# Will this change to a Trainium2 kernel pass its check?

The kernel runs 3 model parts in a row (qformer, siglip, santa) on the 8 cores of one Trainium2 chip. It is written with Tile and Bass and kept as a source tree under src/, which a build step joins into one file. The check builds it, runs it in the instruction-level simulator with the race detector on, and compares the outputs with a reference. The source before the change passes.

## The change

~~~diff
--- a/src/common/setup.py
+++ b/src/common/setup.py
@@ -20,15 +20,20 @@
         for view, source in qformer_load.first_vectors(k, k.stack):
             act.dma_start(out=view, in_=source).then_inc(k.setup_sem, 16)
         k.pid = sp.partition_id()
-        first, *others = qformer_load.own_vectors(k, p, k.stack, half)
-        for view, source in others:
-            sp.dma_start(out=view, in_=source).then_inc(k.setup_sem, 16)
+        parts = qformer_load.own_vectors(k, p, k.stack, half)
+        weights = qformer_load.own_weights(k, p)
+        for i, (t, view, source) in enumerate(weights):
+            if i == 2:
+                for v, x in parts:
+                    sp.dma_start(out=v, in_=x).then_inc(k.setup_sem, 16)
+            sp.dma_start(out=view, in_=source).then_inc(k.w_sems[i], 16)
+            s.counted(k.w_sems[i], 16, t)
         s.counted(k.setup_sem, 16 * len(k.stack.parts), k.stack.raw)
         c.fill(k, s)
         heads.zeros(k, s, p)
         s.pool.settle()
         s.pool.did(nc.gpsimd.memset(k.stack3.raw[:], 0.0))
-    return first
+        qformer_load.later_vectors(k, p, k.stack2)
 def more_vectors(k, name, queue, sem, stack, extra=()):
     parts = [*stack.parts, *[x for _, *xs in extra for x in xs]]
     with Section(k, name) as s:
--- a/src/common/vectors.py
+++ b/src/common/vectors.py
@@ -5,13 +5,16 @@
         self.rows, self.used, self.at, self.parts = rows, 0, {}, []
         self.raw = put(name + "_raw", [rows, 128], dtype)
         self.cols = put(name + "_cols", [128, rows], F32)
-    def add(self, name, src, rows, width=128, start=0, same_rows=False):
-        if not same_rows:
-            self.at[name] = (self.used, rows)
-            self.used += rows
-        r0 = self.at[name][0]
+    def add(self, name, src, rows, width=128, start=0, spread=None):
+        if name not in self.at:
+            n = 4 if spread else rows
+            self.at[name] = (self.used, n)
+            self.used += n
+        first, step = spread or (0, 1)
+        r0 = self.at[name][0] + first
         assert self.used <= self.rows, name
-        self.parts.append((self.raw[r0 : r0 + rows, start : start + width], src.rearrange("(r w) -> r w", w=width)))
+        out = self.raw[r0 : r0 + step * (rows - 1) + 1 : step, start : start + width]
+        self.parts.append((out, src.rearrange("(r w) -> r w", w=width)))
     def turn(self, k, s, bank):
         ps = k.arena.bank(bank, BF)[:, 0 : self.rows]
         a = s.pe.did(k.nc.tensor.transpose(ps, self.raw[:], k.consts.ident[0 : self.rows, 0 : self.rows]))
--- a/src/qformer/cross_attention.py
+++ b/src/qformer/cross_attention.py
@@ -3,12 +3,13 @@
 from src.qformer import heads
 from src.qformer.config import SCALE
 from src.qformer.plan import CROSS
+def queries(k, s, p):
+    ps = k.arena.bank(3)[:, 0:256]
+    a = s.pe.did(chain(k.nc, ps, [(p.w_cq[:, j, :], blocks_of(p.x_all[0], 32, j)) for j in range(6)]))
+    heads.queries(k, s, p, ps, a, "q_b_cq", 1)
 def run(k, s, p):
-    ps = k.arena.bank(5)[:, 0:256]
-    a = s.pe.did(chain(k.nc, ps, [(p.w_cq[:, j, :], blocks_of(p.x_all[0], 32, j)) for j in range(6)]))
-    marks = heads.queries(k, s, p, ps, a, "q_b_cq", 1)
     kT = p.kT[:].rearrange("p r c -> p (r c)")
-    units = [(p.qz[:, u, :], kT, marks[u]) for u in range(3)]
+    units = [(p.qz[:, u, :], kT, []) for u in range(3)]
     a = attend(k, s, units, 8, (heads.whole(lambda t: p.v[:, t, :]), []), SCALE, CROSS, k.attn.views(3, 8), heads.finish(k, s, p))
     s.hand(p.mix_give, a)
 
--- a/src/qformer/inputs.py
+++ b/src/qformer/inputs.py
@@ -8,9 +8,8 @@
     for g, (rows, tokens, slots) in enumerate(((96, slice(0, 12), slice(0, 8)), (80, slice(12, 32), slice(0, 4)), (80, slice(12, 32), slice(4, 8)))):
         ps, ins = turn_blocks(k, [p.x_nat[g][:, 128 * j : 128 * j + 128] for j in range(6)], g, rows)
         a = s.pe.did(ins)
-        line, copy = (s.act, nc.scalar.copy) if g == 1 else (s.dve, nc.vector.tensor_copy)
-        line.wait(a)
-        marks.append(line.did(copy(xT[:, :, slots, tokens], ps.rearrange("p j (c i) -> p j c i", c=slots.stop - slots.start))))
+        s.dve.wait(a)
+        marks.append(s.dve.did(nc.vector.tensor_copy(xT[:, :, slots, tokens], ps.rearrange("p j (c i) -> p j c i", c=slots.stop - slots.start))))
     return marks
 def turn_own(k, s, p, bank):
     ps, ins = turn_blocks(k, [p.x_own[:, 128 * j : 128 * j + 128] for j in range(6)], bank, 32)
--- a/src/qformer/layer.py
+++ b/src/qformer/layer.py
@@ -17,39 +17,56 @@
             line.wait(a)
         b = heads.mask_bias(k, s, p, "q_b_q", 0)
         s.act.wait(b)
-        self_attention.run(k, s, p, self_attention.project(k, s, p, marks), lambda s: memory.turn(k, s, p, a))
+        self_attention.run(k, s, p, self_attention.project(k, s, p, marks))
+        warm(k, 4)
     k.x.scatter("mix0", p.mix_got[0][:], p.mix_give[:])
 def first_out(k, p):
     with Section(k, "q_out0") as s:
-        k.norm.meet(s, p.r, p.x_give, p.xb)
+        k.norm.meet(s, p.r, p.x_give, p.xb, p.memT)
         s.pe.meet(p.w_o, 0, 1, 2)
         own = inputs.turn_own(k, s, p, 3)
+        a = memory.turn(k, s, p)
+        s.pe.wait(a)
         keys = lambda b, *tiles: memory.keys(k, s, p, b, tiles)
-        keys(0, 0, 1)
         ps, a = project(k, s, lambda c: p.w_o[:, c, :], lambda c: p.mix_got[0][:, c, :], 8, 6, 0)
         marks = []
         def rest(s):
+            marks.append(keys(0, 2, 3))
             memory.keys_out(k, s, p, 0, marks[-1])
-            memory.keys_out(k, s, p, 1, keys(1, 0, 1, 2, 3))
-        fill = [lambda s: keys(0, 2), lambda s: marks.append(keys(0, 3)), rest]
+            marks.append(keys(1, 0, 1, 2, 3))
+        fill = [lambda s: keys(0, 0), lambda s: keys(0, 1), rest]
         residual.close(k, s, p, ps, (a, own), ("q_g_a", "q_b_a", None), fill)
+        memory.keys_out(k, s, p, 1, marks[-1])
     k.x.gather("x0", p.x_all[0][:], p.x_give[:].rearrange("p j t -> p (j t)"))
     k.x.scatter("k", p.kT[:], p.k_give[:])
-def values(k, p):
-    with Section(k, "q_values") as s:
+def cross_half(k, p):
+    with Section(k, "q_cross_q") as s:
+        s.pe.meet(p.w_cq, *MEMORY)
         a = k.stack2.turn(k, s, 4)
         s.dve.wait(a)
         s.dve.did(k.nc.vector.tensor_tensor(p.xb[:], p.xb[:], k.wide("q_b_co", 32), ALU.add))
         s.pool.wait(a)
-        heads.mask_bias(k, s, p, "q_b_cq", 1)
-        memory.values(k, s, p)
+        a = heads.mask_bias(k, s, p, "q_b_cq", 1)
+        s.act.wait(a)
+        memory.values(k, s, p, 0)
+        cross_attention.queries(k, s, p)
+        memory.values(k, s, p, 1)
     k.x.scatter("v", p.v[:], p.v_give[:])
-def cross_half(k, p):
     with Section(k, "q_cross") as s:
-        k.attn.meet(s, p.mix_give, p.qz)
-        s.pe.meet(p.w_cq, p.kT, *CROSS.banks())
+        k.attn.meet(s, p.mix_give)
+        s.pe.meet(p.kT, *CROSS.banks())
         cross_attention.run(k, s, p)
     k.x.scatter("mix1", p.mix_got[1][:], p.mix_give[:])
+def second_out(k, p):
+    with Section(k, "q_out1") as s:
+        k.norm.meet(s, p.r, p.x_give, p.xb)
+        s.pe.meet(p.w_co, 0, 1, 2)
+        warm(k, 8)
+        ps, a = project(k, s, lambda c: p.w_co[:, c, :], lambda c: p.mix_got[1][:, c, :], 8, 6, 0)
+        fill = [lambda s: warm(k, 2), lambda s: warm(k, 3), lambda s: warm(k, 14)]
+        residual.close(k, s, p, ps, (a,), ("q_g_c", "q_b_c", "q_b_down"), fill)
+        k.nc.scalar.preload_act_table_set("gelu_apprx_tanh_and_others")
+    k.x.gather("x1", p.x_all[1][:], p.x_give[:].rearrange("p j t -> p (j t)"))
 def ffn(k, p, beside):
     with Section(k, "q_ffn") as s:
         beside(s)
@@ -63,16 +80,6 @@
         k.stack3.turn(k, s, 6)
         warm(k, 12)
     k.x.scatter("y", p.y_got[:], p.y_give[:])
-def second_out(k, p):
-    with Section(k, "q_out1") as s:
-        k.norm.meet(s, p.r, p.x_give, p.xb)
-        s.pe.meet(p.w_co, 0, 1, 2)
-        warm(k, 8)
-        ps, a = project(k, s, lambda c: p.w_co[:, c, :], lambda c: p.mix_got[1][:, c, :], 8, 6, 0)
-        fill = [lambda s: warm(k, 2), lambda s: warm(k, 3), lambda s: warm(k, 14)]
-        residual.close(k, s, p, ps, (a,), ("q_g_c", "q_b_c", "q_b_down"), fill)
-        k.nc.scalar.preload_act_table_set("gelu_apprx_tanh_and_others")
-    k.x.gather("x1", p.x_all[1][:], p.x_give[:].rearrange("p j t -> p (j t)"))
 def close(k, s, p):
     k.norm.meet(s, p.r, p.y0T)
     s.pe.meet(*range(5))
--- a/src/qformer/load.py
+++ b/src/qformer/load.py
@@ -8,12 +8,15 @@
         stack.add("q_" + n, k.ins["qformer_" + n][:], 6)
     return list(stack.parts)
 def own_vectors(k, p, stack, half):
-    own = own_columns(k.pid)
-    n = len(stack.parts)
+    own, n = own_columns(k.pid), len(stack.parts)
     for name in ("b_k", "b_q"):
         stack.add("q_" + name, k.ins["qformer_" + name][own], 1)
     stack.add("mask", half[k.pid, :], 1)
-    return [(p.row_v[:], k.ins["qformer_b_v"][own].unsqueeze(0)), *stack.parts[n:]]
+    return stack.parts[n:]
+def own_weights(k, p):
+    own = own_columns(k.pid)
+    parts = [(t, t[:], blocks(k, n)[:, :, own]) for n, t in (("w_k", p.w_k), ("w_q", p.w_q), ("w_v", p.w_v))]
+    return [*parts, (p.row_v, p.row_v[:], k.ins["qformer_b_v"][own].unsqueeze(0))]
 def later_vectors(k, p, stack):
     i = k.ins
     stack.add("q_b_cq", i["qformer_b_cq"][own_columns(k.pid)], 1)
@@ -25,28 +28,23 @@
     st.load(p.rows, (p.rows[:, 0:768], row("b_ck")), (p.rows[:, 768:1536], row("b_cv")))
 def tokens(k, p):
     return [(t[:], k.ins["qformer_x"][lo:hi, :]) for t, (lo, hi) in zip(p.x_nat, ((0, 96), (96, 176), (176, 256)))]
-def first(k, p, st, row_v):
-    x, own = k.ins["qformer_x"], own_columns(k.pid)
-    for n, t in (("w_q", p.w_q), ("w_v", p.w_v)):
-        st.load(t, (t[:], blocks(k, n)[:, :, own]))
-    st.load(p.row_v, row_v)
+def first(k, p, st):
+    x = k.ins["qformer_x"]
+    st.load(p.x_own, (p.x_own[0:12, :], x[bass.ds(k.pid * 12, 12), :]), (p.x_own[12:32, :], x[bass.ds(k.pid * 20 + 96, 20), :]))
     st.load(p.mem_nat, (p.mem_nat[:], k.ins["qformer_mem"][:, :]))
-    st.load(p.x_own, (p.x_own[0:12, :], x[bass.ds(k.pid * 12, 12), :]), (p.x_own[12:32, :], x[bass.ds(k.pid * 20 + 96, 20), :]))
     memory_rows(k, p, st)
     out_weights(k, "w_o", p.w_o, st)
 def out_weights(k, name, t, st):
     src = k.ins["qformer_" + name].rearrange("(j r) c -> r j c", r=192)
     st.load(t, *[(t[:, e::2, :], src[64 * e : 64 * e + 128, :, :]) for e in range(2)])
-def keys(k, p, st):
-    for half, t in enumerate(p.w_ck):
-        st.load(t, (t[:], blocks(k, "w_ck")[:, :, 384 * half : 384 * half + 384]))
-    st.load(p.w_cq, (p.w_cq[:], blocks(k, "w_cq")[:, :, own_columns(k.pid)]))
-def values(k, p, st):
-    for half, t in enumerate(p.w_cv):
-        st.load(t, (t[:], blocks(k, "w_cv")[:, :, 384 * half : 384 * half + 384]))
+def memory(k, p, st):
+    for name, pair in (("w_ck", p.w_ck), ("w_cv", p.w_cv)):
+        for half, t in enumerate(pair):
+            st.load(t, (t[:], blocks(k, name)[:, :, 384 * half : 384 * half + 384]))
+        if name == "w_ck":
+            st.load(p.w_cq, (p.w_cq[:], blocks(k, "w_cq")[:, :, own_columns(k.pid)]))
 def late(k, p, st):
     out_weights(k, "w_co", p.w_co, st)
     st.load(p.w_up, (p.w_up[:], blocks(k, "w_up")))
-def down_weights(k, p, st):
     st.load(p.w_down, (p.w_down[:], blocks(k, "w_down")))
 
--- a/src/qformer/memory.py
+++ b/src/qformer/memory.py
@@ -3,13 +3,13 @@
 from src.qformer.plan import MEMORY
 def starts(c):
     return c // 2 * 192 + c % 2 * 64
-def turn(k, s, p, free):
-    s.pe.wait(free)
-    for bank, (lo, hi) in ((MEMORY[0], (0, 8)), (7, (8, 11))):
+def turn(k, s, p):
+    for bank, (lo, hi) in zip(MEMORY, ((0, 8), (8, 11))):
         ps, ins = turn_blocks(k, [p.mem_nat[:, 128 * j : 128 * j + 128] for j in range(lo, hi)], bank, 128)
         a = s.pe.did(ins)
-        s.act.wait(a)
-        s.act.did(k.nc.scalar.copy(p.memT[:, lo:hi, :], ps))
+        s.dve.wait(a)
+        a = s.dve.did(k.nc.vector.tensor_copy(p.memT[:, lo:hi, :], ps))
+    return a
 def keys(k, s, p, b, tiles):
     nc, ps = k.nc, k.arena.bank(MEMORY[b])
     for t in tiles:
@@ -23,15 +23,13 @@
     ps = k.arena.bank(MEMORY[b])
     a = s.act.did(k.nc.scalar.copy(p.k_give[:, 4 * b : 4 * b + 4, :], ps.rearrange("p (s r) -> p s r", r=128)))
     s.hand(MEMORY[b], a)
-def values(k, s, p):
+def values(k, s, p, b):
     nc = k.nc
-    for b, bank in enumerate(MEMORY):
-        ps = k.arena.bank(bank)[:, 0:384]
-        chain(nc, ps, [(p.memT[:, j, :], p.w_cv[b][:, j, :]) for j in range(11)], stop=False)
-        a = s.pe.did(nc.tensor.matmul(ps, lhsT=k.consts.ones[0:1, :], rhs=p.rows[:, 768 + 384 * b : 1152 + 384 * b], start=False, stop=True))
-        give = p.v_give[:].rearrange("p (j e) c -> p j e c", e=2)
-        line, copy = (s.dve, nc.vector.tensor_copy) if b else (s.act, nc.scalar.copy)
-        line.wait(a)
-        for e in range(2):
-            line.did(copy(give[:, 2 * b : 2 * b + 2, e, :], ps.rearrange("p (j c) -> p j c", c=192)[:, :, 64 * e : 64 * e + 128]))
+    ps = k.arena.bank(MEMORY[b])[:, 0:384]
+    chain(nc, ps, [(p.memT[:, j, :], p.w_cv[b][:, j, :]) for j in range(11)], stop=False)
+    a = s.pe.did(nc.tensor.matmul(ps, lhsT=k.consts.ones[0:1, :], rhs=p.rows[:, 768 + 384 * b : 1152 + 384 * b], start=False, stop=True))
+    give = p.v_give[:].rearrange("p (j e) c -> p j e c", e=2)
+    s.act.wait(a)
+    for e in range(2):
+        s.act.did(nc.scalar.copy(give[:, 2 * b : 2 * b + 2, e, :], ps.rearrange("p (j c) -> p j c", c=192)[:, :, 64 * e : 64 * e + 128]))
 
--- a/src/qformer/self_attention.py
+++ b/src/qformer/self_attention.py
@@ -24,12 +24,12 @@
             act.wait(m)
             made.append(act.did(nc.scalar.copy(p.v_self[:], vps)))
     return keys, units, values, made
-def run(k, s, p, work, last):
+def run(k, s, p, work):
     keys, units, values, made = work
     values(0)
     units = [(p.qz[:, u, :], p.kT_self[:], [keys, *units[u]]) for u in range(3)]
     groups = heads.whole(lambda t: p.v_self[:, t, :])
-    fill = [lambda s: None, lambda s: values(1), lambda s: None, lambda s: None, last]
+    fill = [lambda s: None, lambda s: values(1)]
     a = attend(k, s, units, 2, (groups, made), SCALE, SELF, k.attn.views(3, 2), heads.finish(k, s, p), fill)
     s.hand(p.mix_give, a)
 
--- a/src/santa/plan.py
+++ b/src/santa/plan.py
@@ -1,7 +1,7 @@
 from src.common.arena import BF, F32
 class Plan:
     def __init__(self, m):
-        p = m.santa.put
+        p = m.early.again().put
         self.w_k, self.w_v = p("t_w_k", [128, 16, 128], BF), p("t_w_v", [128, 16, 128], BF)
         self.w_q, self.w_o = p("t_w_q", [128, 16, 256], BF), p("t_w_o", [128, 16, 256], BF)
         p = m.kept.put
--- a/src/schedule.py
+++ b/src/schedule.py
@@ -28,7 +28,7 @@
         self.early = a.region("early", 42752)
         self.outs = a.region("outs", 24576)
         self.siglip = a.region("siglip", 29120)
-        self.santa = a.region("santa", 24576)
+        self.siglip_out = a.region("siglip_out", 20736)
         self.work = a.region("work", 62 * 1024)
         self.last = self.work.again(36 * 1024)
 class State:
@@ -46,6 +46,7 @@
         self.col, self.wide = columns.col, columns.wide
         self.stream, self.warm = Stream(self), Warm(put, BF)
         self.x_sems = [tc.alloc_semaphore(f"x{i}") for i in range(3)]
+        self.w_sems = [tc.alloc_semaphore(f"w{i}") for i in range(4)]
         self.y0_all = self.nc.dram_tensor("y0_all", [256, 768], BF)
         self.y1_all = self.nc.dram_tensor("y1_all", [256, 1152], BF)
         self.w_rest = self.nc.dram_tensor("w_rest", [128, 1152], BF)
@@ -69,42 +70,39 @@
     p, s, t = QformerPlan(m), SiglipPlan(m), SantaPlan(m)
     with tc.manual_schedule():
         k.x = Exchanges(k, NAMES, [*p.shared(), *s.shared(), *t.shared(), k.y0_all, k.y1_all])
-        row_v = setup(k, p)
-        st.load(p.w_k, (p.w_k[:], qformer_load.blocks(k, "w_k")[:, :, qformer_load.own_columns(k.pid)]))
-        qformer_load.first(k, p, st, row_v)
-        qformer_load.keys(k, p, st)
+        setup(k, p)
+        qformer_load.first(k, p, st)
+        qformer_load.memory(k, p, st)
         qformer.self_half(k, p)
-        more_vectors(k, "vectors2", k.nc.sync, k.vector_sems[0], k.stack2, qformer_load.later_vectors(k, p, k.stack2) or ())
-        qformer_load.values(k, p, st)
-        first_rows, last_rows = siglip_load.out_weights(k, s, st)
+        more_vectors(k, "vectors2", k.nc.sync, k.vector_sems[0], k.stack2)
+        siglip_load.out_rest(k, st)
         qformer.first_out(k, p)
-        qformer.values(k, p)
         st.after(p.x_all[0])
         qformer_load.late(k, p, st)
-        siglip_load.vectors(k, k.stack3)
-        more_vectors(k, "vectors3", k.nc.sync, k.vector_sems[1], k.stack3, santa_load.vectors(k, t, k.stack3))
-        siglip_load.out_rest(k, st)
+        siglip_load.loads(k, s, st)
         qformer.cross_half(k, p)
         st.after(p.mix_got[1])
-        qformer_load.down_weights(k, p, st)
-        siglip_load.loads(k, s, st)
+        siglip_load.out_weights(k, s, st, slice(0, 4))
         qformer.second_out(k, p)
         st.after(p.x_all[1])
-        siglip_load.up_weights(k, s, st)
+        extra = [*siglip_load.vectors(k, k.stack3), *santa_load.vectors(k, t, k.stack3)]
+        more_vectors(k, "vectors3", k.nc.sync, k.vector_sems[1], k.stack3, extra)
         qformer.ffn(k, p, lambda sec: pack(k, sec, s))
         st.after(p.y_got)
-        first_rows()
+        siglip_load.out_weights(k, s, st, slice(4, 8))
+        siglip_load.up_weights(k, s, st)
         between(k, p, s)
         st.after(s.x_all[0])
-        last_rows()
         siglip_load.down_weights(k, s, st)
-        santa_load.cache(k, "k_past", t.k_nat, st)
+        for name, tensor in (("k_past", t.k_nat), ("v_past", t.v_nat)):
+            santa_load.cache(k, name, tensor, st)
         siglip.attention(k, s)
+        st.after(s.mix_got)
+        santa_load.loads(k, t, st, ("w_k", "w_v"))
         siglip.out(k, s)
         santa.turn_keys(k, t)
         st.after(s.x_all[1])
-        santa_load.cache(k, "v_past", t.v_nat, st)
-        santa_load.loads(k, t, st, ("w_k", "w_v", "w_q", "w_o"))
+        santa_load.loads(k, t, st, ("w_q", "w_o"))
         siglip.ffn(k, s)
         last(k, s, t)
         store(k, k.outs[0], k.y0_all)
--- a/src/siglip/attention.py
+++ b/src/siglip/attention.py
@@ -12,7 +12,7 @@
     for i, bank in enumerate((4, 5, 6, 3)):
         ps = k.arena.bank(bank)[0:108, 0:256]
         a = pe.did(chain(nc, ps, [(p.w_qkv[:, j, i, :], blocks_of(p.x_all[0], 32, j)) for j in range(9)]))
-        bias = k.col(f"s_pack{i}", parts=108)
+        bias = k.col("s_pack", i, parts=108)
         if i % 2:
             s.act.wait(a)
             marks.append(s.act.did(nc.scalar.activation(p.qk[:, i, :], ps, ACT.Identity, bias=bias)))
--- a/src/siglip/load.py
+++ b/src/siglip/load.py
@@ -13,21 +13,20 @@
     src = k.ins["siglip_w_o"].rearrange("(r h d) c -> h r d c", r=8, h=2)
     out = k.w_rest.rearrange("(h r e) c -> h r e c", h=2, r=8)
     st.load(k.w_rest, *[(out[h], src[h, :, 64:72, :]) for h in range(2)], run=1152)
-def out_weights(k, p, st):
-    src = k.ins["siglip_w_o"].rearrange("(r h d) c -> r h d c", r=8, h=2)
-    block = lambda t, i, r: (t[:, i, :], src[r, :, 0:64, :])
-    return lambda: st.load(p.w_o[0], *[block(p.w_o[0], i, i) for i in range(4)], run=1152), lambda: st.load(
-        p.w_o[1], *[block(p.w_o[1], i, 4 + i) for i in range(4)], (p.w_o[1][:, 4, :], k.w_rest[:, :]), reads=[k.w_rest], run=1152)
+def out_weights(k, p, st, cores):
+    src = k.ins["siglip_w_o"].rearrange("(r h d) c -> h d r c", r=8, h=2)
+    t = p.w_o[cores.start // 4]
+    parts = [(t[64 * h : 64 * h + 64, 0:4, :], src[h, 0:64, cores, :]) for h in range(2)]
+    rest = [(t[:, 4, :], k.w_rest[:, :])] if cores.stop == 8 else []
+    st.load(t, *parts, *rest, reads=[k.w_rest] if rest else ())
 def vectors(k, stack):
     i = k.ins
     for n in ("g_a", "b_a", "b_o", "g_m", "b_m", "b_down"):
         stack.add("s_" + n, i["siglip_" + n][:], 9)
-    for h in range(2):
-        for e, n in enumerate(("b_q", "b_k")):
-            name = f"s_pack{2 * h + e}"
-            at = 36 * (2 * h + e)
-            stack.add(name, i["siglip_" + n][72 * h : 72 * h + 72], 1, 72)
-            stack.add(name, i["siglip_b_v"][at : at + 36], 1, 36, start=72, same_rows=True)
+    stack.add("s_pack", i["siglip_b_q"][:], 2, 72, spread=(0, 2))
+    stack.add("s_pack", i["siglip_b_k"][:], 2, 72, spread=(1, 2))
+    stack.add("s_pack", i["siglip_b_v"][:], 4, 36, start=72, spread=(0, 1))
     stack.add("s_b_up", i["siglip_b_up"][0:512], 4)
     stack.add("s_b_up4", i["siglip_b_up"][512:538], 1, 26)
+    return ()
 
--- a/src/siglip/plan.py
+++ b/src/siglip/plan.py
@@ -7,9 +7,9 @@
         self.w_qkv = p("s_w_qkv", [128, 9, 4, 108], BF)
         self.w_up = p("s_w_up", [128, 9, 538], BF)
         self.w_down = p("s_w_down", [128, 5, 1152], BF)
-        p = m.santa.again().put
+        p = m.early.again(24576).put
         self.w_raw = [p(f"s_raw_{n}", [128, 9, 144], BF) for n in ("q", "k", "v")]
-        p = m.early.again().put
+        p = m.siglip_out.put
         self.w_o = [p("s_w_o0", [128, 4, 1152], BF), p("s_w_o1", [128, 5, 1152], BF)]
         p = m.kept.put
         self.y1T = p("s_y1T", [128, 9, 32], BF)
~~~

## Review

The diff deletes the region santa, adds siglip_out, and moves the santa weights, s_raw and s_w_o between regions. Which lines of src place tiles in early, outs, siglip, work and last, and define region and again?

~~~text
$ grep -rnE '\.again\(|\.region\(|def (region|again|put)|\.put$|\.(early|outs|siglip|santa|work|last|kept)\b' src
src/schedule.py:15:from src.santa import layer as santa
src/schedule.py:16:from src.santa import load as santa_load
src/schedule.py:17:from src.santa import residual as santa_residual
src/schedule.py:18:from src.santa.plan import Plan as SantaPlan
src/schedule.py:19:from src.siglip import layer as siglip
src/schedule.py:20:from src.siglip import load as siglip_load
src/schedule.py:21:from src.siglip import residual as siglip_residual
src/schedule.py:22:from src.siglip.pack import pack
src/schedule.py:23:from src.siglip.plan import Plan as SiglipPlan
src/schedule.py:27:        self.kept = a.region("kept", 25 * 1024)
src/schedule.py:28:        self.early = a.region("early", 42752)
src/schedule.py:29:        self.outs = a.region("outs", 24576)
src/schedule.py:30:        self.siglip = a.region("siglip", 29120)
src/schedule.py:31:        self.santa = a.region("santa", 24576)
src/schedule.py:32:        self.work = a.region("work", 62 * 1024)
src/schedule.py:33:        self.last = self.work.again(36 * 1024)
src/schedule.py:36:        self.tc, self.nc, self.ins, self.outs = tc, tc.nc, ins, outs
src/schedule.py:39:        put = m.kept.put
src/schedule.py:110:        store(k, k.outs[0], k.y0_all)
src/schedule.py:112:        store(k, k.outs[1], k.y1_all)
src/common/arena.py:23:    def region(self, name, size):
src/common/arena.py:34:    def put(self, name, shape, dtype):
src/common/arena.py:38:    def again(self, offset=0):
src/qformer/plan.py:8:        p = m.early.put
src/qformer/plan.py:13:        p = m.outs.put
src/qformer/plan.py:15:        p = m.kept.put
src/qformer/plan.py:18:        p = m.work.put
src/santa/layer.py:2:from src.santa import attention, keys, projections
src/santa/plan.py:4:        p = m.santa.put
src/santa/plan.py:7:        p = m.kept.put
src/santa/plan.py:9:        p = m.outs.again().put
src/santa/plan.py:12:        p = m.last.put
src/santa/attention.py:3:from src.santa.config import SCALE
src/santa/attention.py:4:from src.santa.keys import TILES
src/siglip/layer.py:7:from src.siglip import attention as heads
src/siglip/layer.py:8:from src.siglip import residual
src/siglip/layer.py:9:from src.siglip.config import FF_BLOCKS
src/siglip/layer.py:10:from src.siglip.plan import ATTEND
src/siglip/plan.py:6:        p = m.siglip.put
src/siglip/plan.py:10:        p = m.santa.again().put
(45 lines in all)
~~~

The grep listed the users: src/qformer/plan.py line 8 fills early, line 13 outs, line 18 work; src/santa/plan.py line 9 reuses outs; region and again are defined in src/common/arena.py, whose bodies it did not show. Which Q-Former tiles lie in early, where the diff now puts s_raw at 24576 and the santa weights at 0, and at which offsets?

~~~text
$ cat -n src/qformer/plan.py | sed -n '1,50p'
1	from src.common.arena import BF, F32
2	from src.common.attend import Rings
3	SELF = Rings(rows=(0, 1), shifted=(2, 3), sums=(5,), outputs=(4,))
4	CROSS = Rings(rows=(0, 1), shifted=(2, 3), sums=(5,), outputs=(4, 6))
5	MEMORY = (6, 5)
6	class Plan:
7	    def __init__(self, m):
8	        p = m.early.put
9	        self.x_nat = [p("x_nat0", [96, 768], BF), p("x_nat1", [80, 768], BF), p("x_nat2", [80, 768], BF)]
10	        self.x_own = p("x_own", [32, 768], BF)
11	        self.mem_nat = p("mem_nat", [128, 1408], BF)
12	        self.w_ck, self.w_cv = ([p(f"{n}{half}", [128, 11, 384], BF) for half in (0, 1)] for n in ("w_ck", "w_cv"))
13	        p = m.outs.put
14	        self.w_o, self.w_co = (p(n, [128, 8, 768], BF) for n in ("w_o", "w_co"))
15	        p = m.kept.put
16	        self.y0T = p("y0T", [128, 6, 32], BF)
17	        self.y0 = p("y0", [32, 768], BF)
18	        p = m.work.put
19	        self.w_q, self.w_k, self.w_v, self.w_cq = (p(n, [128, 6, 128], BF) for n in ("w_q", "w_k", "w_v", "w_cq"))
20	        self.w_up = p("w_up", [128, 6, 384], BF)
21	        self.w_down = p("w_down", [128, 3, 768], BF)
22	        self.xT = p("xT", [128, 6, 256], BF)
23	        self.memT = p("memT", [128, 11, 128], BF)
24	        self.row_v, self.rows = p("q_row_v", [1, 128], BF), p("q_rows", [1, 768 * 2], BF)
25	        self.masked_bias = p("masked_bias", [128, 2], F32)
26	        self.qz = p("qz", [128, 3, 128], BF)
27	        self.kT = p("kT", [128, 8, 128], BF)
28	        self.v = p("v", [128, 8, 128], BF)
29	        self.kT_self = p("kT_self", [128, 256], BF)
30	        self.v_self = p("v_self", [128, 2, 128], BF)
31	        self.k_give, self.v_give = p("k_give", [128, 8, 128], BF), p("v_give", [128, 8, 128], BF)
32	        self.mix_give = p("mix_give", [128, 8, 32], BF)
33	        self.mix_got = [p(f"mix_got{n}", [128, 8, 32], BF) for n in (0, 1)]
34	        self.xb = p("xb", [128, 6, 32], F32)
35	        self.r = p("r", [128, 6, 32], F32)
36	        self.x_give = p("x_give", [128, 6, 32], BF)
37	        self.x_all = [p(f"x_all{n}", [128, 8, 6 * 32], BF) for n in (0, 1)]
38	        self.hid = p("hid", [128, 3, 256], BF)
39	        self.y_give = p("y_give", [128, 8, 6 * 32], BF)
40	        self.y_got = p("y_got", [128, 8, 6 * 32], BF)
41	    def shared(self):
42	        return [self.kT, self.v, *self.mix_got, *self.x_all, self.y_got]
~~~

It showed the early tiles: 3x1536+1536+2816 = 8960, then w_ck0, w_ck1, w_cv0, w_cv1 of 11x384x2 = 8448 each, so w_ck1 covers 17408 to 25856 and w_cv0 25856 to 34304. The diff issues siglip_load.loads before cross_half runs memory.values on w_cv. Likely hazard: s_raw overwrites w_cv0. How does Stream order a load against earlier tenants?

~~~text
$ cat -n src/common/stream.py | sed -n '1,60p'
1	SLOTS = 8
2	RUN = 768
3	def chunks(n, run=RUN):
4	    parts = -(-n // run)
5	    cuts = [n * i // parts for i in range(parts + 1)]
6	    return [slice(a, b) for a, b in zip(cuts, cuts[1:])]
7	class Stream:
8	    def __init__(self, k):
9	        self.k, self.turn, self.gate = k, 0, None
10	        self.ring = [k.tc.alloc_semaphore(f"ring{i}") for i in range(SLOTS)]
11	    def load(self, tensor, *parts, reads=(), run=RUN):
12	        sem, nc = self.ring[self.turn % SLOTS], self.k.nc
13	        self.turn += 1
14	        gate, self.gate = self.gate, None
15	        tensors = [t[:] for t in (tensor, gate, *reads) if t is not None]
16	        pieces = [(v[..., c], x[..., c]) for v, x in parts for c in chunks(v.shape[-1], run)]
17	        with self.k.tc.tile_critical(name=f"load{self.turn}", done={(sem, 16 * len(pieces)): tensors}):
18	            if gate is not None:
19	                nc.sync.keepalive_nop([nc.sync.lower_ap(gate[:])])
20	            for view, source in pieces:
21	                nc.sync.dma_start(out=view, in_=source).then_inc(sem, 16)
22	    def after(self, buffer):
23	        self.gate = buffer
~~~

The earlier lines gave the early offsets by put order alone, while region and again in src/common/arena.py remain unread. Does again(24576) in the diff start its first put at byte 24576 of the same region, and does any size check or alias record limit it?

~~~text
$ cat -n src/common/arena.py | sed -n '1,60p'
1	from concourse import mybir
2	BF = mybir.dt.bfloat16
3	F32 = mybir.dt.float32
4	SIZE = {BF: 2, F32: 4}
5	SLAB = 206 * 1024
6	class Arena:
7	    def __init__(self, nc):
8	        self.nc = nc
9	        self.base = (nc.sbuf_base + 31) // 32 * 32
10	        self.slab = nc.alloc_sbuf_tensor("slab", [128, SLAB], mybir.dt.uint8)
11	        self.top = 0
12	        self.psum = [nc.alloc_psum_tensor(f"bank{i}", [128, 512], F32) for i in range(8)]
13	        self.tensors = {t.name: t for t in self.psum}
14	    def at(self, name, shape, dtype, offset):
15	        n = SIZE[dtype]
16	        for s in shape[1:]:
17	            n *= s
18	        end = offset + (n + 31) // 32 * 32
19	        assert end <= SLAB, f"{name} ends at {end}, past the slab"
20	        t = self.nc.alloc_sbuf_tensor_at(name, list(shape), dtype, offset=self.base + offset)
21	        self.tensors[t.name] = t
22	        return t, end
23	    def region(self, name, size):
24	        r = Region(self, name, self.top, size)
25	        self.top += size
26	        assert self.top <= SLAB, f"{name} ends at {self.top}"
27	        return r
28	    def bank(self, i, dtype=F32):
29	        ap = self.psum[i][:]
30	        return ap if dtype == F32 else ap.bitcast(dtype)
31	class Region:
32	    def __init__(self, arena, name, start, size):
33	        self.arena, self.name, self.start, self.size, self.top = arena, name, start, size, start
34	    def put(self, name, shape, dtype):
35	        t, self.top = self.arena.at(name, shape, dtype, self.top)
36	        assert self.top <= self.start + self.size, f"{name} ends at {self.top - self.start} of {self.size} in {self.name}"
37	        return t
38	    def again(self, offset=0):
39	        return Region(self.arena, self.name, self.start + offset, self.size - offset)
~~~

Stream issues each load on the nc.sync queue in a critical section, with a gate only where after was set; again(24576) starts at early start plus 24576 with no alias record in arena.py, so s_raw spans 24576 to 32352 and meets w_ck1 and w_cv0. Does siglip_load.loads, which the diff moves before cross_half, load s_raw, and which tiles first?

~~~text
$ cat -n src/siglip/load.py | sed -n '1,40p'
1	def blocks(k, name):
2	    return k.ins["siglip_" + name].rearrange("(j p) c -> p j c", p=128)
3	def loads(k, p, st):
4	    for t, name in zip(p.w_raw, ("w_q", "w_k", "w_v")):
5	        st.load(t, (t[:], blocks(k, name)))
6	def up_weights(k, p, st):
7	    st.load(p.w_up, (p.w_up[:], blocks(k, "w_up")))
8	def down_weights(k, p, st):
9	    src = k.ins["siglip_w_down"]
10	    whole = src[0:512, :].rearrange("(j p) c -> p j c", p=128)
11	    st.load(p.w_down, (p.w_down[:, 0:4, :], whole), (p.w_down[0:26, 4, :], src[512:538, :]))
12	def out_rest(k, st):
13	    src = k.ins["siglip_w_o"].rearrange("(r h d) c -> h r d c", r=8, h=2)
14	    out = k.w_rest.rearrange("(h r e) c -> h r e c", h=2, r=8)
15	    st.load(k.w_rest, *[(out[h], src[h, :, 64:72, :]) for h in range(2)], run=1152)
16	def out_weights(k, p, st):
17	    src = k.ins["siglip_w_o"].rearrange("(r h d) c -> r h d c", r=8, h=2)
18	    block = lambda t, i, r: (t[:, i, :], src[r, :, 0:64, :])
19	    return lambda: st.load(p.w_o[0], *[block(p.w_o[0], i, i) for i in range(4)], run=1152), lambda: st.load(
20	        p.w_o[1], *[block(p.w_o[1], i, 4 + i) for i in range(4)], (p.w_o[1][:, 4, :], k.w_rest[:, :]), reads=[k.w_rest], run=1152)
21	def vectors(k, stack):
22	    i = k.ins
23	    for n in ("g_a", "b_a", "b_o", "g_m", "b_m", "b_down"):
24	        stack.add("s_" + n, i["siglip_" + n][:], 9)
25	    for h in range(2):
26	        for e, n in enumerate(("b_q", "b_k")):
27	            name = f"s_pack{2 * h + e}"
28	            at = 36 * (2 * h + e)
29	            stack.add(name, i["siglip_" + n][72 * h : 72 * h + 72], 1, 72)
30	            stack.add(name, i["siglip_b_v"][at : at + 36], 1, 36, start=72, same_rows=True)
31	    stack.add("s_b_up", i["siglip_b_up"][0:512], 4)
32	    stack.add("s_b_up4", i["siglip_b_up"][512:538], 1, 26)
~~~

siglip_load.loads loads s_raw for w_q, w_k and w_v, ungated after late; by the diff it stands before q_cross_q reads w_cv. Open: whether memory.values waits for s_raw or is only reordered past it. Which src lines define Section, its meet, hand and wait handling, and every tile_critical that declares reads or writes?

~~~text
$ grep -rnE 'class |tile_critical|def (meet|hand|settle|counted|did|wait)\b|keepalive_nop|tile_release|release|alias' src/common
src/common/norm.py:6:class Norm:
src/common/norm.py:10:    def meet(self, s, *more):
src/common/warm.py:2:class Warm:
src/common/arena.py:6:class Arena:
src/common/arena.py:31:class Region:
src/common/lines.py:2:class Line:
src/common/lines.py:5:    def did(self, ins):
src/common/lines.py:9:    def wait(self, *marks):
src/common/lines.py:12:    def meet(self, *tensors):
src/common/lines.py:15:    def settle(self):
src/common/lines.py:18:class Section:
src/common/lines.py:25:    def hand(self, tensor, *marks):
src/common/lines.py:30:    def counted(self, sem, total, *tensors):
src/common/lines.py:34:        self.guard = self.k.tc.tile_critical(name=self.name, done=self.done)
src/common/stream.py:7:class Stream:
src/common/stream.py:17:        with self.k.tc.tile_critical(name=f"load{self.turn}", done={(sem, 16 * len(pieces)): tensors}):
src/common/stream.py:19:                nc.sync.keepalive_nop([nc.sync.lower_ap(gate[:])])
src/common/consts.py:4:class Consts:
src/common/vectors.py:3:class Stack:
src/common/vectors.py:20:class Columns:
src/common/exchange.py:2:class Exchanges:
src/common/attend.py:6:class Rings:
src/common/attend.py:86:class Scratch:
src/common/attend.py:91:    def meet(self, s, *more):
~~~

The grep pointed to src/common/lines.py, where Section, meet, hand and counted stand. How does a Section declare reads and writes and its done counts?

~~~text
$ cat -n src/common/lines.py | sed -n '1,60p'
1	import re
2	class Line:
3	    def __init__(self, engine, sem, psum):
4	        self.engine, self.sem, self.psum, self.n = engine, sem, psum, 0
5	    def did(self, ins):
6	        ins.then_inc(self.sem, 1)
7	        self.n += 1
8	        return self, self.n
9	    def wait(self, *marks):
10	        for line, n in marks:
11	            self.engine.wait_ge(line.sem, n)
12	    def meet(self, *tensors):
13	        tensors = [self.psum[t] if isinstance(t, int) else t for t in tensors]
14	        self.engine.clobber_nop([self.engine.lower_ap(t[:]) for t in tensors])
15	    def settle(self):
16	        if self.n:
17	            self.engine.wait_ge(self.sem, self.n)
18	class Section:
19	    def __init__(self, k, name):
20	        self.k, self.name, self.done, self.handed = k, name, {}, set()
21	        nc, psum = k.nc, k.arena.psum
22	        engines = {"pe": nc.tensor, "act": nc.scalar, "dve": nc.vector, "pool": nc.gpsimd}
23	        self.pe, self.act, self.dve, self.pool = (Line(e, k.sems[n], psum) for n, e in engines.items())
24	        self.lines = self.pe, self.act, self.dve, self.pool
25	    def hand(self, tensor, *marks):
26	        tensor = self.k.arena.psum[tensor] if isinstance(tensor, int) else tensor
27	        for line, n in marks:
28	            self.done.setdefault((line.sem, n), []).append(tensor[:])
29	        self.handed.add(tensor.name)
30	    def counted(self, sem, total, *tensors):
31	        self.done[(sem, total)] = [t[:] for t in tensors]
32	        self.handed.update(t.name for t in tensors)
33	    def __enter__(self):
34	        self.guard = self.k.tc.tile_critical(name=self.name, done=self.done)
35	        self.guard.__enter__()
36	        return self
37	    def __exit__(self, kind, value, trace):
38	        if kind is None:
39	            tensors = self.k.arena.tensors
40	            for line in self.lines:
41	                if not line.n:
42	                    continue
43	                body = " ".join(str(i) for i in self.k.nc.cur_bb.bb.instructions if str(i.engine) == str(line.engine.engine))
44	                named = dict.fromkeys(re.findall(r"sym_ap\(([^)]*)\)", body))
45	                rest = [tensors[n][:] for n in named if n in tensors and n not in self.handed]
46	                self.done.setdefault((line.sem, line.n), []).extend(rest)
47	        return self.guard.__exit__(kind, value, trace)
~~~

For each of its four lines that counted, Section on exit adds to done, under the line's last count, the arena tensors that this engine's instructions name and that were not handed over. Open: whether Tile compares byte ranges across differently named tensors, and what it or the simulator does with a read of bytes that a later-named tile has overwritten. Which lib lines treat overlap or such reads?

~~~text
$ grep -rnE 'overlap|overwritten|another tensor|stale|uninit|unwritten|clobber_nop|owner' lib/concourse
(library or docs, not printed)
~~~

The lib grep pointed to an overlaps method in tile_rust.pyi line 941, but did not answer how differently named tensors at one address are treated. Do the docs pages state whether Tile orders them by bytes?

~~~text
$ grep -rnE 'same bytes|alias|another tensor|overlapp|alloc_sbuf_tensor_at|now belong|last wrote|clobber_nop|raw tensor|uninitiali|unwritten' docs
(library or docs, not printed)
~~~

The docs grep answered the ordering question: docs/trainium-docs/programming-models/02-tile.md line 154 says of two tensors that alloc_sbuf_tensor_at placed on shared bytes under different names that Tile orders accesses to them like overlapping ones to a single tensor, in ordinary code and where a body begins or ends. What do lines 140 to 182 add on edges and waits?

~~~text
$ cat -n docs/trainium-docs/programming-models/02-tile.md | sed -n '140,182p'
(library or docs, not printed)
~~~

Lines 153 and 154, on sections with done=, bear on it: a body's access to a tensor comes after prior work on that tensor, and at the borders of a body two such aliases are ordered as if they were one, so values would likely wait for s_raw rather than run before it. Other points remain open: the diff cuts the self-attention fill to two entries and drops the qz marks. How does attend use fill?

~~~text
$ grep -rnE 'fill|def queries|masked_bias|marks|def mask_bias|qz' src
src/common/norm.py:20:def layer_norm(k, s, x, ready, own, twice, width, eps, gain, bank, fill=()):
src/common/norm.py:28:    fill, near = list(fill), x
src/common/norm.py:37:    if fill:
src/common/norm.py:38:        fill.pop(0)(s)
src/common/norm.py:49:    if fill:
src/common/norm.py:50:        fill.pop(0)(s)
src/common/norm.py:57:    if fill:
src/common/norm.py:58:        fill.pop(0)(s)
src/common/lines.py:9:    def wait(self, *marks):
src/common/lines.py:10:        for line, n in marks:
src/common/lines.py:25:    def hand(self, tensor, *marks):
src/common/lines.py:27:        for line, n in marks:
src/common/setup.py:27:        c.fill(k, s)
src/common/consts.py:15:    def fill(self, k, s):
src/common/ffn.py:6:    marks = []
src/common/ffn.py:10:            pe.wait(marks[m - len(banks)])
src/common/ffn.py:13:        marks.append(act.did(nc.scalar.activation(hid[0:n, m, :], ps, ACT.Gelu_apprx_tanh, bias=bias(m))))
src/common/ffn.py:14:    return marks
src/common/ffn.py:18:    marks = []
src/common/ffn.py:23:            pe.wait(marks[i - len(banks)])
src/common/ffn.py:33:        marks.append(line.did(copy(out[:, j : j + n, :, :], ps.rearrange("p (j s t) -> p j s t", j=n, t=32))))
src/common/ffn.py:34:    return marks
src/common/attend.py:11:def attend(k, s, units, tiles, values, scale, rings, scratch, finish, fill=()):
src/common/attend.py:17:    groups, value_marks = values
src/common/attend.py:18:    fill, read, turned, exped, freed, summed = list(fill), [], [], [], [], []
src/common/attend.py:69:        pe.wait(*value_marks)
src/common/attend.py:79:        if fill:
src/common/attend.py:80:            fill.pop(0)(s)
src/qformer/self_attention.py:30:    units = [(p.qz[:, u, :], p.kT_self[:], [keys, *units[u]]) for u in range(3)]
src/qformer/self_attention.py:32:    fill = [lambda s: None, lambda s: values(1), lambda s: None, lambda s: None, last]
src/qformer/self_attention.py:33:    a = attend(k, s, units, 2, (groups, made), SCALE, SELF, k.attn.views(3, 2), heads.finish(k, s, p), fill)
src/qformer/layer.py:14:        marks = inputs.turn_x(k, s, p)
src/qformer/layer.py:20:        self_attention.run(k, s, p, self_attention.project(k, s, p, marks), lambda s: memory.turn(k, s, p, a))
src/qformer/layer.py:30:        marks = []
src/qformer/layer.py:32:            memory.keys_out(k, s, p, 0, marks[-1])
src/qformer/layer.py:34:        fill = [lambda s: keys(0, 2), lambda s: marks.append(keys(0, 3)), rest]
src/qformer/layer.py:35:        residual.close(k, s, p, ps, (a, own), ("q_g_a", "q_b_a", None), fill)
src/qformer/layer.py:49:        k.attn.meet(s, p.mix_give, p.qz)
src/qformer/layer.py:59:        marks = up(k, s, p.w_up, lambda j: blocks_of(p.x_all[1], 32, j), 6, BLOCKS, lambda m: k.col("q_b_up", m), p.hid, (0, 1, 2))
src/qformer/layer.py:60:        marks = down(k, s, p.w_down, p.hid, marks, 6, BLOCKS, p.y_give, (3, 4, 5))
(81 lines in all)
~~~

Fill is popped only while nonempty at src/common/attend.py lines 79 to 80 and src/common/norm.py, so a shorter list is safe; the lines did not show queries or mask_bias. In src/qformer/heads.py, which engines read masked_bias and write qz, given that the diff has just s.act wait for mask_bias?

~~~text
$ cat -n src/qformer/heads.py | sed -n '1,60p'
1	from concourse import mybir
2	ALU = mybir.AluOpType
3	ACT = mybir.ActivationFunctionType
4	def queries(k, s, p, ps, ready, name, which):
5	    nc, act, dve, col, m = k.nc, s.act, s.dve, k.col, k.col("mask")
6	    low, up = slice(0, 64), slice(64, 128)
7	    dve.wait(ready)
8	    a = dve.did(nc.vector.tensor_scalar(p.qz[low, 0, :], ps[low, 0:128], col(name, parts=64), None, ALU.add))
9	    act.wait(ready)
10	    b = act.did(nc.scalar.activation(p.qz[up, 1, :], ps[up, 128:256], ACT.Identity, bias=col(name, parts=64, start=64)))
11	    c = dve.did(nc.vector.tensor_scalar(p.qz[low, 2, :], ps[low, 128:256], col(name, parts=64), m[low, :], ALU.add, ALU.mult))
12	    bias = p.masked_bias[up, which : which + 1]
13	    d = act.did(nc.scalar.activation(p.qz[up, 2, :], ps[up, 0:128], ACT.Identity, bias=bias, scale=m[up, :]))
14	    return [a], [b], [c, d]
15	def zeros(k, s, p):
16	    for rows, u in ((slice(64, 128), 0), (slice(0, 64), 1)):
17	        s.pool.settle()
18	        s.pool.did(k.nc.gpsimd.memset(p.qz[rows, u, :], 0.0))
19	def mask_bias(k, s, p, name, which):
20	    s.pool.settle()
21	    return s.pool.did(k.nc.gpsimd.tensor_tensor(p.masked_bias[:, which : which + 1], k.col(name), k.col("mask"), ALU.mult))
22	def whole(value):
23	    return lambda u: [(slice(0, 128), slice(0, 128), value)]
24	def finish(k, s, p):
25	    nc, dve, m = k.nc, s.dve, k.col("mask")
26	    g = p.mix_give[:].rearrange("p s t -> p (s t)")
27	    def run(u, o, r, marks):
28	        dve.wait(*marks)
29	        if u < 2:
30	            rows = slice(64 * u, 64 * u + 64)
31	            return dve.did(nc.vector.tensor_tensor(g[rows, 128 * u : 128 * u + 128], o[rows, 0:128], r[rows, :], ALU.mult))
32	        for rows, cols in ((slice(0, 64), slice(128, 256)), (slice(64, 128), slice(0, 128))):
33	            a = dve.did(nc.vector.scalar_tensor_tensor(g[rows, cols], o[rows, 0:128], m[rows, :], r[rows, :], ALU.mult, ALU.mult))
34	        return a
35	    return run
~~~

heads.py answered it: queries reads masked_bias just on act at lines 12 to 13, and the diff makes act wait for mask_bias, so that hazard closes. The w_cv0 overlap stays as the one likely to fire. What does the check report for memory.values reading w_cv0 after the s_raw loads?

## Verdict

1. The change puts s_raw into early at 24576 instead of the santa region, and issues siglip_load.loads before cross_half; it also moves memory.values from the section q_values, ahead of the late loads, into q_cross_q, behind them.
2. Placement (src/qformer/plan.py lines 9-12, src/common/arena.py lines 34-39): 3x1536 + 1536 + 2816 = 8960, then four tiles of 11x384x2 = 8448. w_cv0 covers 25856 to 34304. s_raw is three tiles of 9x144x2 = 2592, covering 24576 to 32352. They share 25856 to 32352.
3. Before, s_raw lay in santa, apart from w_cv0, and values ran earlier than those loads. Now the program order is load w_cv0, load s_raw (src/siglip/load.py lines 3-5), read w_cv0.
4. The loads and q_cross_q are sections with done=, so by the Tile page, lines 153-154, values likely waits for the s_raw DMAs and then reads their bytes as w_cv0. No race or compile refusal follows from this; the order itself is wrong.
5. Closed: the regions add up to 25600 + 42752 + 24576 + 29120 + 20736 + 63488 = 206272, below 210944. The shorter fill is safe (src/common/attend.py lines 79-80). masked_bias in queries is read by act alone, which now waits for it (src/qformer/heads.py lines 12-13).
6. Open: spread in Stack.add against k.col, and the w_sems counts, were not followed to the end; both weigh less. The s_raw overlap weighs most and likely fires as a bad read.

Forecast: bad read.

## The check

~~~text
tile_stack_qformer_siglip_santa.py: 42 modules, 1377 lines
E   concourse.bass_interp.WorkerFailure: Worker process crashed during simulation: 2 (exit code 1), 3 (exit code 1), 4 (exit code 1), 5 (exit code 1), 6 (exit code 1), 7 (exit code 1), 8 (exit code 1)
E   Worker 2 raised RuntimeError: Attempt to read data for sbuf tensor timed_kernel/w_cv0_121 (id: 34) accessed memory that's potentially conflicting with
E     - timed_kernel/s_raw_q_159 (debug: Some(OpDebugInfo(OpDebugInfoData { op_name: None, tensorizer_id: None, filename: Some("tile_stack_qformer_siglip_santa.py"), lineno: Some(23), bass_funcname: Some("common_arena__Arena.at"), kernel_name: Some("test_tile_stack_qformer_siglip_santa:timed_kernel"), 
E    [len(self.mem_ids) = 112]
E   caused by RuntimeError: in instruction I-741: OpDebugInfo(OpDebugInfoData { op_name: None, tensorizer_id: None, filename: Some("tile_stack_qformer_siglip_santa.py"), lineno: Some(47), bass_funcname: Some("common_matmul__chain"), kernel_name: Some("test_tile_stack_qformer_siglip_santa:timed_kernel"), 
E   (The other workers' errors are in this exception's `raised`, and on stderr.)
1 failed
~~~

## Finding the cause

The check answered: a chain in worker 2 read w_cv0 on bytes last written as s_raw_q. A cure could move s_raw to early bytes that no later Q-Former code reads. Which src lines read or load w_raw, x_nat, x_own, mem_nat and w_ck, and the santa weights that share early?

~~~text
$ grep -rnE 'w_raw|x_nat|x_own|mem_nat|w_ck|early|t\.w_[kvqo]|siglip_load\.loads|memory\.(turn|keys|values)|"w_k", "w_v"|pack\(' src
src/schedule.py:28:        self.early = a.region("early", 42752)
src/schedule.py:82:        siglip_load.loads(k, s, st)
src/schedule.py:90:        qformer.ffn(k, p, lambda sec: pack(k, sec, s))
src/schedule.py:101:        santa_load.loads(k, t, st, ("w_k", "w_v"))
src/common/setup.py:9:        for t, sem, (view, source) in zip(p.x_nat, k.x_sems, qformer_load.tokens(k, p)):
src/qformer/layer.py:28:        a = memory.turn(k, s, p)
src/qformer/layer.py:30:        keys = lambda b, *tiles: memory.keys(k, s, p, b, tiles)
src/qformer/layer.py:35:            memory.keys_out(k, s, p, 0, marks[-1])
src/qformer/layer.py:39:        memory.keys_out(k, s, p, 1, marks[-1])
src/qformer/layer.py:51:        memory.values(k, s, p, 0)
src/qformer/layer.py:53:        memory.values(k, s, p, 1)
src/qformer/inputs.py:9:        ps, ins = turn_blocks(k, [p.x_nat[g][:, 128 * j : 128 * j + 128] for j in range(6)], g, rows)
src/qformer/inputs.py:15:    ps, ins = turn_blocks(k, [p.x_own[:, 128 * j : 128 * j + 128] for j in range(6)], bank, 32)
src/qformer/plan.py:8:        p = m.early.put
src/qformer/plan.py:9:        self.x_nat = [p("x_nat0", [96, 768], BF), p("x_nat1", [80, 768], BF), p("x_nat2", [80, 768], BF)]
src/qformer/plan.py:10:        self.x_own = p("x_own", [32, 768], BF)
src/qformer/plan.py:11:        self.mem_nat = p("mem_nat", [128, 1408], BF)
src/qformer/plan.py:12:        self.w_ck, self.w_cv = ([p(f"{n}{half}", [128, 11, 384], BF) for half in (0, 1)] for n in ("w_ck", "w_cv"))
src/qformer/plan.py:19:        self.w_q, self.w_k, self.w_v, self.w_cq = (p(n, [128, 6, 128], BF) for n in ("w_q", "w_k", "w_v", "w_cq"))
src/qformer/memory.py:8:        ps, ins = turn_blocks(k, [p.mem_nat[:, 128 * j : 128 * j + 128] for j in range(lo, hi)], bank, 128)
src/qformer/memory.py:17:        w, col = p.w_ck[at // 384], at % 384
src/qformer/load.py:30:    return [(t[:], k.ins["qformer_x"][lo:hi, :]) for t, (lo, hi) in zip(p.x_nat, ((0, 96), (96, 176), (176, 256)))]
src/qformer/load.py:33:    st.load(p.x_own, (p.x_own[0:12, :], x[bass.ds(k.pid * 12, 12), :]), (p.x_own[12:32, :], x[bass.ds(k.pid * 20 + 96, 20), :]))
src/qformer/load.py:34:    st.load(p.mem_nat, (p.mem_nat[:], k.ins["qformer_mem"][:, :]))
src/qformer/load.py:41:    for name, pair in (("w_ck", p.w_ck), ("w_cv", p.w_cv)):
src/qformer/load.py:44:        if name == "w_ck":
src/santa/plan.py:4:        p = m.early.again().put
src/siglip/pack.py:1:def pack(k, s, p):
src/siglip/pack.py:3:    w_q, w_k, w_v = p.w_raw
src/siglip/plan.py:10:        p = m.early.again(24576).put
src/siglip/plan.py:11:        self.w_raw = [p(f"s_raw_{n}", [128, 9, 144], BF) for n in ("q", "k", "v")]
src/siglip/load.py:4:    for t, name in zip(p.w_raw, ("w_q", "w_k", "w_v")):
~~~

The grep answered it: x_nat, x_own and mem_nat are read in src/qformer/inputs.py lines 9 and 15 and src/qformer/memory.py line 8, and w_raw in src/siglip/pack.py, which src/schedule.py calls at line 90, before line 101 loads the santa w_k and w_v. Does moving s_raw to the start of early cure the bad read?

The message names a read of w_cv0 in a chain on bytes last written through s_raw_q. The early region puts w_cv0 at 25856 to 34304 (src/qformer/plan.py lines 8-12), and src/siglip/plan.py line 10 starts s_raw at 24576, so s_raw_q covers 24576 to 27168. src/schedule.py line 82 issues the s_raw loads before cross_half, whose section q_cross_q runs memory.values (src/qformer/layer.py lines 51 and 53). In program order w_cv0 is loaded, s_raw is loaded over part of it, and values then reads it. The diff line with m.early.again(24576), joined with the loads moved ahead of cross_half, set it off. Bytes 0 to 7776 held x_nat, x_own and part of mem_nat, whose reads end in q_out0, before those loads.

~~~diff
--- a/src/siglip/plan.py
+++ b/src/siglip/plan.py
@@ -7,7 +7,7 @@
         self.w_qkv = p("s_w_qkv", [128, 9, 4, 108], BF)
         self.w_up = p("s_w_up", [128, 9, 538], BF)
         self.w_down = p("s_w_down", [128, 5, 1152], BF)
-        p = m.early.again(24576).put
+        p = m.early.again().put
         self.w_raw = [p(f"s_raw_{n}", [128, 9, 144], BF) for n in ("q", "k", "v")]
         p = m.siglip_out.put
         self.w_o = [p("s_w_o0", [128, 4, 1152], BF), p("s_w_o1", [128, 5, 1152], BF)]
~~~

The check likely passes: the s_raw loads then overwrite x_nat, x_own and mem_nat after their last reads in program order, w_cv0 and w_cv1 stay intact until memory.values, and pack reads s_raw before the santa loads reuse those bytes. The spread rows remain unproven.

~~~text
tile_stack_qformer_siglip_santa.py: 42 modules, 1377 lines
Relative error of output 0 in the simulator: 3.465e-03
Relative error of output 1 in the simulator: 4.517e-03
Relative error of output 2 in the simulator: 5.242e-03
1 passed
~~~

## Why

The failure lies in the early region. src/qformer/plan.py lines 8-12 put w_cv0 at bytes 25856 to 34304, and the changed src/siglip/plan.py started the s_raw tiles at 24576, so s_raw_q, up to 27168, shared bytes with it. src/schedule.py line 82 issued the s_raw loads after the load of w_cv0 but before cross_half, where memory.values reads it. The check reported a read of w_cv0 potentially conflicting with s_raw_q. Moving just s_raw to the start of early, over x_nat, x_own and part of mem_nat, made the check pass; keeping the placement and issuing the loads later was not tried.

To carry away: the run failed with s_raw loaded over part of w_cv0 before its last read, while the source before and the version that passed kept the s_raw tiles off w_cv0's bytes.

Read before the verdict: src/qformer/plan.py:1-50, src/common/stream.py:1-60, src/common/arena.py:1-60, src/siglip/load.py:1-40, src/common/lines.py:1-60, docs/trainium-docs/programming-models/02-tile.md:140-182, src/qformer/heads.py:1-60.
